# Will this change to a Trainium2 kernel pass its check?

The kernel runs 3 model parts in a row (bertb, ebf, cerebras) on the 8 cores of one Trainium2 chip. It is written with Tile and Bass and kept as a source tree under src/, which a build step joins into one file. The check builds it, runs it in the instruction-level simulator with the race detector on, and compares the outputs with a reference. The source before the change passes.

## The change

~~~diff
--- a/src/bertb/attend.py
+++ b/src/bertb/attend.py
@@ -31,15 +31,15 @@
     nc.vector.wait_ge(att["mx"], 3 * g + 3)
     if g >= 8:
         nc.vector.wait_ge(att["rw"], g - 7)
-    softmax.neg_max(nc, k.t["nm"][0:m, g % 8 : g % 8 + 1], k.t["pm"][0:m, 3 * g % 12 : 3 * g % 12 + 3], att["nm"])
+    softmax.neg_max(nc, k.t["nm"][0:m, g % 8, 64:65], k.t["pm"][0:m, 3 * g % 12 : 3 * g % 12 + 3], att["nm"])
 def turn(k, c, u):
     nc, att = k.nc, k.s.att
     m, g = units(c)[u][1], unit0(c) + u
     nc.tensor.wait_ge(att["nm"], g + 1)
     if u == 0 and c >= 2:
         nc.tensor.wait_ge(att["mv"], c - 1)
-    row = k.arena.bank(mix_bank(c), 1, m, 128 * u, row0=64)
-    nc.tensor.matmul(row, k.t["nm"][0:m, g % 8 : g % 8 + 1], k.t["ident"][0:m, 0:m], start=True, stop=True).then_inc(att["rw"], 1)
+    rows = k.arena.bank(mix_bank(c), 128, m, 128 * u)
+    nc.tensor.matmul(rows, k.t["nm"][0:m, g % 8], k.t["ident"][0:m, 0:m], start=True, stop=True).then_inc(att["rw"], 1)
 def row_copy(k, c):
     head, q0, nq = CHUNKS[c]
     k.nc.scalar.wait_ge(k.s.att["rw"], unit0(c + 1))
--- a/src/bertb/attend_order.py
+++ b/src/bertb/attend_order.py
@@ -29,6 +29,7 @@
     nc.vector.wait_ge(s.pe, n.pe)
     for edge in (slice(0, 4), slice(T - SEG0 + 4, T - SEG0 + 12)):
         nc.vector.memset(k.t["mixa"][:, edge], 0.0)
+    y.wait(nc.vector, project.columns(k, y))
     for j, piece in enumerate(PIECES[:EARLY]):
         run(k, (attend.score, *piece))
         if j % 2:
--- a/src/bertb/ffn.py
+++ b/src/bertb/ffn.py
@@ -111,10 +111,12 @@
             op = accumulate(k.nc, halves(k, i, DOWN[i])[b], [(t["hidT"][:, h, COLS[i]], part)], start=False, stop=h == 23)
         if h == 23 or (i == 0 and h % 6 == 5):
             y.up("pe", op)
-    def run(self, late_pads):
+    def run(self, late_pads, following):
         k, y, self.late_pads = self.k, self.y, late_pads
         for step, i, h in FLOW[3:]:
-            if step in ("project", "turn"):
+            if step == "next":
+                following()
+            elif step in ("project", "turn"):
                 getattr(self, step)(i)
             else:
                 getattr(self, step)(i, h)
--- a/src/bertb/plan.py
+++ b/src/bertb/plan.py
@@ -20,7 +20,6 @@
         ("own", [120, 2, D], BF16, 67136),
         ("gm_bm", [120, 2, D], BF16, 70208),
         ("pm", [128, 12], F32, 73280),
-        ("nm", [128, 16], BF16, 73344),
         ("bkq", [128, 3], F32, 73376),
         ("y0a", [128, 384], BF16, 73568),
         ("y0b", [120, D], BF16, 75104),
@@ -30,6 +29,7 @@
         ("mixa", [64, PAD - SEG0 + 4], BF16, 4096),
         ("send", [128, 8, LOC], BF16, 6688),
         ("rinv", [64, 512], F32, 9632),
+        ("nm", [128, 8, 128], BF16, 11712),
     ]
     ffn = [
         ("zhat1", [120, D], BF16, 13824),
@@ -43,6 +43,7 @@
     return hid | A.table(arena, A.WORK, A.END, first + over_xs + ffn)
 PROJECT_AT = 20
 TURN_AT, UP_AT = 16, 20
+NEXT_AT = 18
 BESIDE = 12
 def flow():
     out = [("vec", 1, 0), ("project", 1, 0), ("turn", 1, 0)]
@@ -54,12 +55,12 @@
         if x >= UP_AT:
             out += up0[(x - UP_AT) * BESIDE // (48 - UP_AT) : (x - UP_AT + 1) * BESIDE // (48 - UP_AT)]
     for h in range(24):
-        out += up0[BESIDE + h : BESIDE + h + 1] + [("down", 0, h)]
+        out += [("next", 0, 0)] * (h == NEXT_AT) + up0[BESIDE + h : BESIDE + h + 1] + [("down", 0, h)]
     return out
 def raises(step, tile, h):
     if step == "down":
         return int(h % 24 == 23 if tile else h % 6 == 5)
-    return {"vec": 3, "project": 1 + tile, "turn": 2, "up": 1}[step]
+    return {"vec": 3, "project": 1 + tile, "turn": 2, "next": 2, "up": 1}[step]
 PE_PROJECT, PE_ATTEND, PE_VEC = 1, 18, 21
 FLOW, AFTER = flow(), {}
 PE_END = PE_VEC
--- a/src/bertb/project.py
+++ b/src/bertb/project.py
@@ -29,11 +29,13 @@
         tile(k, y, tiles, i)
     heads = {"row": select(k, y, k.t["rows0"][0:1, B_KQV : B_KQV + 576].rearrange("p (i c) -> p i c", i=3), ("row", 48))}
     heads["k"] = select(k, y, k.t["wkqv"][:, 0], ("wk", 32))
+    warm(k, 6, 4)
     columns = biases(k, y, heads["row"])
     heads["q"] = select(k, y, k.t["wkqv"][:, 1], ("wq", 32))
     for engine in (k.nc.scalar, k.nc.vector):
         y.wait(engine, columns)
     chunk(k, y, tiles, 0, 0, heads["k"])
+    warm(k, 6, 3)
     chunk(k, y, tiles, 0, 1, heads["q"])
     for i in range(4, 10):
         tile(k, y, tiles, i)
@@ -126,6 +128,9 @@
     nc.gpsimd.tensor_tensor(halves[0], halves[0], halves[1], ALU.add).then_inc(s.pool, 1)
     nc.gpsimd.memset(k.t["send"][64:128], 0.0).then_inc(s.pool, 1)
     return n._replace(pool=n.pool + 7)
+def columns(k, y):
+    k.nc.vector.wait_ge(k.s.pe, PE_ATTEND)
+    return y.up("dve", k.nc.vector.memset(k.t["nm"][:], 0.0))
 def windows(tensor, first, width):
     rows, cols = tensor.shape
     return bass.AP(tensor, first, [[cols, rows], [32, 24], [1, width]])
--- a/src/ebf/attend.py
+++ b/src/ebf/attend.py
@@ -61,24 +61,26 @@
     def taps(self, g):
         self.done["taps", g] = conv.taps(self.k, self.y, g, 7, self.done["bank7"])
     def project(self, g):
-        self.done["project"] = conv.project(self.k, self.y, g, 7, self.done["bank7"])
+        self.done["project", g] = conv.project(self.k, self.y, g, 7, self.done["bank7"])
     def local(self, g):
-        if g in (0, 1, 2):
+        if g < 3:
             self.done["bank7"] = conv.gate(self.k, self.y, g, 7, self.done["taps", g])
-        elif g == 3:
-            self.done["bank7"] = conv.local(self.k, self.y, 0, 7, self.done["project"])
-    def begin(self, queries, bank4):
-        self.bank4 = bank4
+        elif g < 5:
+            self.done["bank7"] = conv.local(self.k, self.y, g - 3, 7, self.done["project", g - 3])
+    def begin(self, queries, bank4, gained):
+        self.bank4, self.done["bank7"] = bank4, gained
         self.y.wait(self.k.nc.tensor, queries)
         self.score(0)
+        self.taps(0)
         tables.load(self.k, tables.LOG_EXP)
         self.bias(0)
         self.bias(1)
         self.exponential(0)
     def run(self, gained):
         k, y, t = self.k, self.y, self.k.t
-        self.done["bank7"] = gained
-        steps = iter(ATTEND[1:])
+        self.local(0)
+        y.wait(k.nc.tensor, gained)
+        steps = iter(ATTEND[2:])
         for p in range(HEADS // 2 + 1):
             if 0 < p < HEADS // 2:
                 self.bias(2 * p)
@@ -91,7 +93,8 @@
             elif p:
                 self.copy(2 * p - 2)
                 self.copy(2 * p - 1)
-            self.local(p - 1)
+            if p:
+                self.local(p)
             if p < HEADS // 2:
                 self.exponential(2 * p + 1)
             for step, i in steps:
--- a/src/ebf/gate.py
+++ b/src/ebf/gate.py
@@ -72,10 +72,10 @@
         else:
             y.up("act", nc.scalar.activation(out=out, in_=src, func=ACT.Identity, bias=bias[c], scale=gain[c]))
     return y.at("dve"), y.at("pool"), y.at("act")
-def edges(k, y, gained):
-    t = k.t
+def edges(k, y, gained, chunks):
+    u, par = k.t["uT"][:, chunks], k.t["par"]
     y.wait(k.nc.vector, *gained)
     for side, edge in ((2, slice(0, 4)), (3, slice(LOC - 4, LOC))):
-        y.up("dve", k.nc.vector.tensor_scalar(t["uT"][:, :, edge], t["uT"][:, :, edge], t["par"][:, side : side + 1], None, ALU.mult))
+        y.up("dve", k.nc.vector.tensor_scalar(u[:, :, edge], u[:, :, edge], par[:, side : side + 1], None, ALU.mult))
     return y.at("dve")
 
--- a/src/ebf/hand.py
+++ b/src/ebf/hand.py
@@ -8,7 +8,6 @@
     nc.gpsimd.wait_ge(s.tx, 64)
     nc.gpsimd.wait_ge(s.dve, n.dve)
     nc.gpsimd.wait_ge(s.act, n.act)
-    exchange.gather(k, k.dram["y1_all"][:, :], x, "seg2", "R p f -> S (R p) f")
     norm.stats(nc, s, n.dve, halves(x), t["stat"], m, 0, EPS, t["par"], [(s.dve, n.dve), (s.act, n.act)])
     norm.apply(nc, s, n.dve + 4, n.pool + 1, t["xhat3"][:], x, t["stat"], m, 0)
     return n._replace(dve=n.dve + 5, pool=n.pool + 1)
@@ -26,5 +25,6 @@
     nc.gpsimd.wait_ge(s.dve, n.dve + 1)
     to, mine = t["hand_all"][:].rearrange("p r c q -> p r (c q)"), t["hand_own"][:].rearrange("p c q -> p (c q)")
     exchange.gather(k, to, mine, "hand", "R p f -> S p R f")
+    exchange.gather(k, k.dram["y1_all"][:, :], t["y1"][0:m, :], "seg2", "R p f -> S (R p) f")
     return n._replace(dve=n.dve + 1, pe=n.pe + 1)
 
--- a/src/ebf/merge.py
+++ b/src/ebf/merge.py
@@ -2,7 +2,7 @@
 from src.common.mm import accumulate, cols, pair
 from src.common.types import ACT, ALU
 from src.common.vec import column
-from src.ebf import conv, taps
+from src.ebf import taps
 from src.ebf.config import LOC, MID, OWN, near
 from src.ebf.plan import B_MERGE
 def project(k, y):
@@ -21,7 +21,6 @@
     taps.merge(k, y, 8, 12)
     y.wait(nc.scalar, turned[1])
     copied.append(y.up("act", nc.scalar.copy(flat(1), k.arena.bank16(1, 128, 3 * LOC))))
-    conv.local(k, y, 1, 5, conv.project(k, y, 1, 5, copied[0]))
     stream.arrived(nc.tensor, k.s, w)
     y.wait(nc.tensor, *copied)
     done = []
--- a/src/ebf/norm_in.py
+++ b/src/ebf/norm_in.py
@@ -9,7 +9,7 @@
     norm.stats(nc, s, y.n.dve, halves(x), t["stat"], LOC, 16, EPS, t["par"])
     norm.apply(nc, s, y.n.dve + 4, y.n.pool + 1, t["xhat"][:], x, t["stat"], LOC, 16)
     y.add(dve=5, pool=1)
-    y.wait(nc.tensor, y.at("dve"))
+    y.wait(nc.tensor, y.at("dve"), y.at("act"))
     transpose.to_psum(nc, s, k.arena, t["xhat"], t["ident"], LOC, (0, 1))
     y.add(pe=2)
     nc.vector.wait_ge(s.pe, y.n.pe - 1)
--- a/src/ebf/plan.py
+++ b/src/ebf/plan.py
@@ -5,20 +5,19 @@
 from src.common.types import BF16, F32
 from src.ebf.config import D, LOC, MID, OWN
 def attend_flow():
-    out = [("score", 0)]
+    out, local = [("score", 0), ("taps", 0)], [("taps", 1), ("taps", 2), ("project", 0), ("project", 1)]
     for p in range(6):
         out += [("product", 2 * p - 2)] * (p > 0) + [("turn", 2 * p)] + [("score", p + 1)] * (p < 5)
-        out += [(("taps", p), ("project", 0))[p == 3]] * (p < 4) + [("product", 2 * p - 1)] * (p > 0) + [("turn", 2 * p + 1)]
+        out += local[p : p + 1] + [("product", 2 * p - 1)] * (p > 0) + [("turn", 2 * p + 1)]
     return out + [("product", 10), ("product", 11)]
-PE_NORM = before.PE_END
-PE_KEYS = PE_NORM + 2
+PE_KEYS = before.PE_END
 PE_GATE = PE_KEYS + 8
 PE_QUERIES = PE_GATE + 27
 PE_ATTEND = PE_QUERIES + 6
 ATTEND = attend_flow()
 AFTER = {step: PE_ATTEND + i + 1 for i, step in enumerate(ATTEND)}
 PE_PROJECT = PE_ATTEND + len(ATTEND)
-PE_MERGE = PE_PROJECT + 9
+PE_MERGE = PE_PROJECT + 8
 PE_NORM_M = PE_MERGE + 5
 PE_UP = PE_NORM_M + 3
 PE_DOWN = PE_UP + 12
@@ -88,7 +87,7 @@
         bias(1),
     ]
     for b in range(2):
-        out.append(Unit(f"ebf_out{b}", [128, 6, D], by_chunks(rows("out", D * b, D * b + D), 3), PE_PROJECT + 3))
+        out.append(Unit(f"ebf_out{b}", [128, 6, D], by_chunks(rows("out", D * b, D * b + D), 3), AFTER["project", 1]))
     out.append(Unit("ebf_o", [128, 6, D], by_chunks(w("o", 0, D), 3), PE_MERGE))
     for b in range(2):
         out.append(Unit(f"ebf_merge{b}", [128, 6, D], by_chunks(rows("merge", D * b, D * b + D), 3), PE_NORM_M))
--- a/src/schedule.py
+++ b/src/schedule.py
@@ -37,8 +37,7 @@
             pid = consts.index(k)
             k.u.update(stream.place(arena, bertb_plan.units(ins) + ebf_plan.units(ins, dram["pbpad"], pid) + cer_plan.units(ins, pid)))
             first += [u.tensor[:] for u in k.u.values()]
-            n = bertb(k, pid)
-            n = ebf(k, n, pid)
+            n = ebf(k, *bertb(k, pid), pid)
         store(nc, tc, pid, [(outs[0][:, :], dram["y0"][:, :])])
         last = [x[:] for name, x in late.items() if name != "y2_all0"] + [t[name][:] for name in cer_plan.FROM_BEFORE]
         last += [u.tensor[:] for u in k.u.values() if u.name.startswith("cerebras")] + [arena.psum[:], dram["y1_all"][:]]
@@ -81,9 +80,12 @@
     stream.load(nc, s, units[2:upto])
     nc.sync.wait_ge(s.keys, exchange.ARRIVED)
     stream.load(nc, s, units[upto:])
-    flow.run(x1_pads)
-    n = norms.norm_m1(k, y.n, [bertb_plan.AFTER["down", 1, x] for x in (23, 47)])
-    return taps.select(k, n)
+    marks = []
+    def following():
+        y.n = taps.select(k, norms.norm_m1(k, y.n, [bertb_plan.AFTER["down", 1, x] for x in (23, 47)]))
+        marks.extend(norm_in.emit(k, y))
+    flow.run(x1_pads, following)
+    return y, marks
 def early_loads(k, pid):
     early = [u for u in k.u.values() if not u.after]
     step = lambda lo, hi: stream.load(k.nc, k.s, early[lo:hi])
@@ -98,10 +100,8 @@
     cer_load.columns(k, pid)
     load.own_last(k, pid)
     step(8, 11)
-def ebf(k, n, pid):
-    y = Tally(k, n)
-    h_a, h_g = norm_in.emit(k, y)
-    keys, values = ebf_project.keys_values(k, y, h_a)
+def ebf(k, y, normed, pid):
+    keys, values = ebf_project.keys_values(k, y, normed[0])
     ready = y.n.dve
     ebf_project.send(k, y, keys, values)
     n = y.n
@@ -117,9 +117,9 @@
     queries = y.at("act")
     gained = gate.gains(k, y, scaled)
     attention = ebf_attend.Attention(k, y, rows)
-    attention.begin(queries, scaled)
+    attention.begin(queries, scaled, gate.edges(k, y, gained[:1], slice(0, 7)))
     taps.late_pads(k, y, gained)
-    attention.run(gate.edges(k, y, gained))
+    attention.run(gate.edges(k, y, gained, slice(7, 12)))
     exchange.grant(k, "hand_free", dve=y.n.dve)
     output.send(k, y.n)
     y.n = cer_load.zero(k, y.n)
~~~

## Review

The change moves tile nm into the attention overlay at 11712, reorders the ebf steps and moves norm_in before the end of flow.run. Which tiles and offsets does src/bertb/plan.py set around nm?

~~~text
$ cat -n src/bertb/plan.py | sed -n '1,80p'
1	from concourse import bass
2	from src.bertb.config import D, HALF, LOC, SEG0, T, WIDE
3	from src.common import arena as A
4	from src.common.stream import Unit, by_chunks
5	from src.common.types import BF16, F32
6	PAD = T + 8
7	def tensors(arena):
8	    first = [
9	        ("xs", [128, 10, D], BF16, 0),
10	        ("xT", [128, 6, PAD], BF16, 15360),
11	        ("wkqv", [128, 3, 6, 192], BF16, 30816),
12	        ("ka", [128, T], BF16, 42336),
13	        ("kb", [128, T], BF16, 44896),
14	        ("qa", [128, T], BF16, 47456),
15	        ("qbn", [64, PAD], BF16, 50016),
16	        ("qb", [128, 8 * HALF], BF16, 52608),
17	        ("vab", [128, 10, 2, 128], BF16, 54080),
18	        ("recv", [128, 8, WIDE], BF16, 59200),
19	        ("rows0", [128, 2112], BF16, 62272),
20	        ("own", [120, 2, D], BF16, 67136),
21	        ("gm_bm", [120, 2, D], BF16, 70208),
22	        ("pm", [128, 12], F32, 73280),
23	        ("nm", [128, 16], BF16, 73344),
24	        ("bkq", [128, 3], F32, 73376),
25	        ("y0a", [128, 384], BF16, 73568),
26	        ("y0b", [120, D], BF16, 75104),
27	    ]
28	    over_xs = [
29	        ("pt", [128, 4, 512], BF16, 0),
30	        ("mixa", [64, PAD - SEG0 + 4], BF16, 4096),
31	        ("send", [128, 8, LOC], BF16, 6688),
32	        ("rinv", [64, 512], F32, 9632),
33	    ]
34	    ffn = [
35	        ("zhat1", [120, D], BF16, 13824),
36	        ("gm_bm0", [128, 2, 384], BF16, 33856),
37	        ("x1T", [128, 6, WIDE], BF16, 55616),
38	        ("tmp1", [120, D], F32, 57920),
39	        ("tmp0", [128, 384], F32, 62752),
40	        ("zhat0", [128, 384], BF16, 67136),
41	    ]
42	    hid = A.table(arena, A.DIAG, A.WORK, [("hidT", [128, 24, WIDE], BF16, 21504)])
43	    return hid | A.table(arena, A.WORK, A.END, first + over_xs + ffn)
44	PROJECT_AT = 20
45	TURN_AT, UP_AT = 16, 20
46	BESIDE = 12
47	def flow():
48	    out = [("vec", 1, 0), ("project", 1, 0), ("turn", 1, 0)]
49	    up0 = [("up", 0, h) for h in range(24)]
50	    for h in range(24):
51	        out += [("project", 0, 0)] * (h == PROJECT_AT) + [("up", 1, h)]
52	    for x in range(48):
53	        out += [("turn", 0, 0)] * (x == TURN_AT) + [("down", 1, x)]
54	        if x >= UP_AT:
55	            out += up0[(x - UP_AT) * BESIDE // (48 - UP_AT) : (x - UP_AT + 1) * BESIDE // (48 - UP_AT)]
56	    for h in range(24):
57	        out += up0[BESIDE + h : BESIDE + h + 1] + [("down", 0, h)]
58	    return out
59	def raises(step, tile, h):
60	    if step == "down":
61	        return int(h % 24 == 23 if tile else h % 6 == 5)
62	    return {"vec": 3, "project": 1 + tile, "turn": 2, "up": 1}[step]
63	PE_PROJECT, PE_ATTEND, PE_VEC = 1, 18, 21
64	FLOW, AFTER = flow(), {}
65	PE_END = PE_VEC
66	for item in FLOW:
67	    PE_END += raises(*item)
68	    AFTER[item] = PE_END
69	ATT = {"sc": 48, "mx": 48, "nm": 16, "rw": 16, "rc": 5, "st": 50, "ex": 50, "av": 50, "mv": 5}
70	B_KQV, B_O, B_DOWN = 0, 576, 1344
71	def units(ins):
72	    wo, up, down = ins["bertb_w_o"], ins["bertb_w_up"], ins["bertb_w_down"]
73	    lo, hi = slice(0, 64), slice(64, 128)
74	    out = []
75	    for h in range(2):
76	        a = bass.AP(wo, 128 * h * D, [[D, 64], [192 * D, 4], [1, D]])
77	        b = bass.AP(wo, 64 * D, [[D, 64], [192 * D, 4], [1, D]])
78	        out.append(Unit(f"bertb_wo{h}", [128, 4, D], [(lo, a), (hi, b)], AFTER["project", 0, 0]))
79	    for b in range(4):
80	        src = up[:, 768 * b : 768 * b + 768].rearrange("(k p) n -> p k n", p=128)
~~~

Lines 9 to 42 of src/bertb/plan.py show xs at 0 to 15360, rinv from 9632 to 11680, and zhat1 from 13824; the diff puts the new nm from 11712 to 13760 (8 x 128 x 2 bytes = 2048), so nm overlays xs only there. Hazards: nm against late xs readers, and unwritten nm columns in a Tensor stationary. Who reads xs, and what does PE_ATTEND cover?

~~~text
$ cat -n src/bertb/project.py | sed -n '1,80p'
1	from concourse import bass
2	from src.bertb.config import HALF, HEAD, SEG0, T
3	from src.bertb.plan import B_KQV, PE_ATTEND
4	from src.common import tables
5	from src.common.mm import accumulate, warm
6	from src.common.tally import Tally
7	from src.common.types import ACT, ALU, U32
8	CHUNKS = ((0, 512), (512, 512), (1024, 256))
9	ON_ACT = (1, 3, 5, 7)
10	def frames(k, n):
11	    nc, s, t = k.nc, k.s, k.t
12	    nc.gpsimd.wait_ge(s.pool, n.pool)
13	    for name in ("qa", "ka", "kb", "qb"):
14	        nc.gpsimd.memset(t[name][64:128, :], 0.0).then_inc(s.pool, 1)
15	    nc.gpsimd.wait_ge(s.pool, n.pool + 4)
16	    for head in range(2):
17	        nc.gpsimd.memset(t["vab"][:, :, head, HEAD:], 1.0).then_inc(s.pool, 1)
18	    nc.gpsimd.wait_ge(s.pool, n.pool + 6)
19	    for name in ("ka", "kb"):
20	        nc.gpsimd.memset(t[name][64:65, :], 1.0).then_inc(s.pool, 1)
21	    return n._replace(pool=n.pool + 8)
22	def emit(k, n):
23	    y = Tally(k, n)
24	    tables.load(k, tables.LOG_EXP)
25	    k.nc.tensor.wait_ge(k.s.pool, 4)
26	    warm(k, 6, 5)
27	    tiles = {}
28	    for i in range(4):
29	        tile(k, y, tiles, i)
30	    heads = {"row": select(k, y, k.t["rows0"][0:1, B_KQV : B_KQV + 576].rearrange("p (i c) -> p i c", i=3), ("row", 48))}
31	    heads["k"] = select(k, y, k.t["wkqv"][:, 0], ("wk", 32))
32	    columns = biases(k, y, heads["row"])
33	    heads["q"] = select(k, y, k.t["wkqv"][:, 1], ("wq", 32))
34	    for engine in (k.nc.scalar, k.nc.vector):
35	        y.wait(engine, columns)
36	    chunk(k, y, tiles, 0, 0, heads["k"])
37	    chunk(k, y, tiles, 0, 1, heads["q"])
38	    for i in range(4, 10):
39	        tile(k, y, tiles, i)
40	    chunk(k, y, tiles, 1, 0)
41	    select(k, y, k.t["wkqv"][:, 2], ("wv", 32))
42	    chunk(k, y, tiles, 1, 1)
43	    chunk(k, y, tiles, 2, 0)
44	    chunk(k, y, tiles, 2, 1)
45	    assert y.n.pe == PE_ATTEND
46	    return y.n
47	def select(k, y, w, arrived):
48	    rows, i, _ = w.shape
49	    k.nc.vector.wait_ge(k.s.first[arrived[0]], arrived[1])
50	    mask = k.t["par"][0:rows, 0:1].bitcast(U32).unsqueeze(1).broadcast_to([rows, i, 64])
51	    y.wait(k.nc.vector, y.at("dve"))
52	    return y.up("dve", k.nc.vector.copy_predicated(w[:, :, 0:64], mask, w[:, :, 128:192]))
53	def biases(k, y, row):
54	    nc, t = k.nc, k.t
55	    y.wait(nc.tensor, row)
56	    for j in range(2):
57	        op = nc.tensor.matmul(
58	            k.arena.bank(7, 128, 1, j), t["rows0"][:, B_KQV + 192 * j : B_KQV + 192 * j + 128], t["ones"][:, 0:1], start=True, stop=True
59	        )
60	    y.wait(nc.vector, y.up("pe", op))
61	    y.up("dve", nc.vector.tensor_copy(t["bkq"][:, 0:2], k.arena.bank(7, 128, 2)))
62	    return y.up("dve", nc.vector.tensor_scalar(t["bkq"][:, 2:3], k.arena.bank(7, 128, 1, 1), 0.125, None, ALU.mult))
63	def tile(k, y, tiles, i):
64	    nc, t = k.nc, k.t
65	    bank = i % 4
66	    nc.tensor.wait_ge(k.s.first[f"x{i // 2}"], 16)
67	    if i >= 4:
68	        y.wait(nc.tensor, tiles[i - 4])
69	    for c in range(6):
70	        op = nc.tensor.transpose(k.arena.bank16(bank, 128, 128, 128 * c), t["xs"][:, i, 128 * c : 128 * c + 128], t["ident"][:])
71	    there = y.up("pe", op)
72	    src = k.arena.bank16(bank, 128, 768).rearrange("p (c q) -> p c q", c=6)
73	    dst = t["xT"][:, :, 128 * i : 128 * i + 128]
74	    if i in ON_ACT:
75	        y.wait(nc.scalar, there)
76	        tiles[i] = y.up("act", nc.scalar.copy(dst, src))
77	    else:
78	        y.wait(nc.vector, there)
79	        tiles[i] = y.up("dve", nc.vector.tensor_copy(dst, src))
80	def chunk(k, y, tiles, c, j, weights=None):
~~~

Which banks and rows does turn write in src/bertb/attend.py, and which rows does row_copy read?

~~~text
$ cat -n src/bertb/attend.py | sed -n '1,80p'
1	from concourse import bass
2	from src.bertb.config import SEG0, T
3	from src.common import softmax
4	from src.common.mm import accumulate
5	from src.common.types import ACT, ALU, AX
6	CHUNKS = (("a", 512, 512), ("a", 1024, 256), ("b", 256, 480), ("a", 0, 512), ("b", 0, 256))
7	KEYS = ((0, 512), (512, 512), (1024, 256))
8	N_KEY = T // 128
9	N_UNIT = sum(-(-q // 128) for _, _, q in CHUNKS)
10	RING = 4
11	def units(c):
12	    _, q0, nq = CHUNKS[c]
13	    return [(q0 + u, min(128, nq - u)) for u in range(0, nq, 128)]
14	def unit0(c):
15	    return sum(len(units(i)) for i in range(c))
16	def mix_bank(c):
17	    return 7 - c % 2
18	def score(k, c, u, piece):
19	    nc, att = k.nc, k.s.att
20	    head, (q, m) = CHUNKS[c][0], units(c)[u]
21	    key, n = KEYS[piece]
22	    j = 3 * (unit0(c) + u) + piece
23	    ps = k.arena.bank(j % 3, m, n)
24	    pair = (k.t[f"q{head}"][:, q : q + m], k.t[f"k{head}"][:, key : key + n])
25	    accumulate(nc, ps, [pair], after=(att["mx"], j - 2) if j >= 3 else None).then_inc(att["sc"], 1)
26	    nc.vector.wait_ge(att["sc"], j + 1)
27	    nc.vector.tensor_reduce(k.t["pm"][0:m, j % 12 : j % 12 + 1], ps, AX.X, ALU.max).then_inc(att["mx"], 1)
28	def negate(k, c, u):
29	    nc, att = k.nc, k.s.att
30	    m, g = units(c)[u][1], unit0(c) + u
31	    nc.vector.wait_ge(att["mx"], 3 * g + 3)
32	    if g >= 8:
33	        nc.vector.wait_ge(att["rw"], g - 7)
34	    softmax.neg_max(nc, k.t["nm"][0:m, g % 8 : g % 8 + 1], k.t["pm"][0:m, 3 * g % 12 : 3 * g % 12 + 3], att["nm"])
35	def turn(k, c, u):
36	    nc, att = k.nc, k.s.att
37	    m, g = units(c)[u][1], unit0(c) + u
38	    nc.tensor.wait_ge(att["nm"], g + 1)
39	    if u == 0 and c >= 2:
40	        nc.tensor.wait_ge(att["mv"], c - 1)
41	    row = k.arena.bank(mix_bank(c), 1, m, 128 * u, row0=64)
42	    nc.tensor.matmul(row, k.t["nm"][0:m, g % 8 : g % 8 + 1], k.t["ident"][0:m, 0:m], start=True, stop=True).then_inc(att["rw"], 1)
43	def row_copy(k, c):
44	    head, q0, nq = CHUNKS[c]
45	    k.nc.scalar.wait_ge(k.s.att["rw"], unit0(c + 1))
46	    k.nc.scalar.copy(k.t[f"q{head}"][64:65, q0 : q0 + nq], k.arena.bank(mix_bank(c), 1, nq, row0=64)).then_inc(k.s.att["rc"], 1)
47	def turned(k, e):
48	    nc, att = k.nc, k.s.att
49	    c, i = e // N_KEY, e % N_KEY
50	    head, q0, nq = CHUNKS[c]
51	    if i == 0:
52	        nc.tensor.wait_ge(att["rc"], c + 1)
53	    keys, queries = k.t[f"k{head}"][:, 128 * i : 128 * i + 128], k.t[f"q{head}"][:, q0 : q0 + nq]
54	    accumulate(nc, k.arena.bank(3 + e % 3, 128, nq), [(keys, queries)], after=(att["ex"], e - 2) if e >= 3 else None).then_inc(att["st"], 1)
55	def exponential(k, c, i):
56	    nc, att = k.nc, k.s.att
57	    nq, e = CHUNKS[c][2], N_KEY * c + i
58	    nc.scalar.wait_ge(att["st"], e + 1)
59	    if e >= RING:
60	        nc.scalar.wait_ge(att["av"], e - RING + 1)
61	    nc.scalar.activation(out=k.t["pt"][:, e % RING, 0:nq], in_=k.arena.bank(3 + e % 3, 128, nq), func=ACT.Exp).then_inc(att["ex"], 1)
62	def product(k, c, i):
63	    nc, att = k.nc, k.s.att
64	    head, _, nq = CHUNKS[c]
65	    e = N_KEY * c + i
66	    values, exps = k.t["vab"][:, i, "ab".index(head), :], k.t["pt"][:, e % RING, 0:nq]
67	    accumulate(
68	        nc, k.arena.bank(mix_bank(c), 128, nq), [(values, exps)], start=i == 0, stop=i == N_KEY - 1, after=(att["ex"], e + 1)
69	    ).then_inc(att["av"], 1)
70	def log_sum(k, y, c):
71	    nc, att, t = k.nc, k.s.att, k.t
72	    nq = CHUNKS[c][2]
73	    nc.scalar.wait_ge(att["av"], N_KEY * (c + 1))
74	    if c:
75	        nc.scalar.wait_ge(att["mv"], c)
76	    return y.up("act", nc.scalar.activation(out=t["rinv"][:, 0:nq], in_=k.arena.bank(mix_bank(c), 64, nq, row0=64), func=ACT.Ln))
77	def inverse(k, y, c, log):
78	    rinv = k.t["rinv"][:, 0 : CHUNKS[c][2]]
79	    y.wait(k.nc.scalar, log)
80	    return y.up("act", k.nc.scalar.activation(out=rinv, in_=rinv, func=ACT.Exp, scale=-1.0))
~~~

The moved call to norm_in.emit in the middle of flow.run is a further hazard, for banks and for semaphore counts. The following step now runs at h == 18 of the last down loop. What does src/bertb/ffn.py do with y, PE counts, banks and engines?

~~~text
$ cat -n src/bertb/ffn.py | sed -n '1,80p'
1	from src.bertb import norms
2	from src.bertb.config import LOC, WIDE
3	from src.bertb.plan import AFTER, ATT, B_DOWN, B_O, FLOW, PE_END
4	from src.common import hidden, stream, vec
5	from src.common.mm import accumulate, cols, pair
6	from src.common.types import ACT
7	from src.common.vec import column
8	from src.ebf import taps
9	COLS = (slice(0, 64), slice(64, WIDE))
10	TOKENS = (slice(0, 64), slice(64, LOC))
11	PROJECT, UP, DOWN = (1, 0), ((3, 5, 0, 2), (3, 4, 5, 0)), (4, 6)
12	EARLY = 6
13	def halves(k, i, bank):
14	    if i:
15	        return [pair(k.arena, bank, 128)[:, b] for b in range(2)]
16	    return [k.arena.bank(bank, 64, 384, row0=64 * b) for b in range(2)]
17	def pads(k, y):
18	    y.wait(k.nc.gpsimd, y.at("pool"))
19	    for name in ("recv", "hidT"):
20	        y.up("pool", k.nc.gpsimd.memset(k.t[name][:, :, LOC:], 0.0))
21	def late_pads(k, y):
22	    y.wait(k.nc.gpsimd, (k.s.pe, AFTER["turn", 1, 0]))
23	    return [y.up("pool", k.nc.gpsimd.memset(ap, 0.0)) for ap in (k.t["x1T"][:, :, LOC:], k.t["rows1"][:])]
24	class Flow:
25	    def __init__(self, k, y, pads):
26	        self.k, self.y, self.pads, self.free, self.there, self.bias = k, y, pads, {}, {}, cols(k.t["vec"], column("bertb_b_up"), 24)
27	    def beside(self):
28	        k, y = self.k, self.y
29	        out = {35: [self.vec], 37: [lambda: self.residual(1)], 42: [lambda: self.project(1)]}
30	        for c in range(EARLY):
31	            out.setdefault(36 + c, []).append(lambda c=c: taps.gate(k, y, c, c + 1))
32	        return out
33	    def vec(self):
34	        k, y = self.k, self.y
35	        k.nc.tensor.wait_ge(k.s.att["mx"], ATT["mx"])
36	        y.n = vec.transpose(k.nc, k.s, y.n, k.arena, k.t["vec_rows"], k.t["ident"], k.t["vec"], 2)
37	        self.free[2] = y.at("dve")
38	        taps.query_bias(k, y)
39	    def residual(self, i):
40	        k, t = self.k, self.k.t
41	        k.nc.tensor.wait_ge(k.s.first["own"], 64)
42	        k.nc.tensor.wait_ge(k.s.first["rows0"], 32)
43	        rows, m = ((64, 64), (120, 128))[i]
44	        for b, ps in enumerate(halves(k, i, PROJECT[i])):
45	            accumulate(k.nc, ps, [(t["ident"][0:rows, 0:m], t["own"][0:rows, i, 384 * b : 384 * b + 384])], stop=False)
46	        for b, ps in enumerate(halves(k, i, PROJECT[i])):
47	            accumulate(k.nc, ps, [(t["ones"][:, 0:m], t["rows0"][:, B_O + 384 * b : B_O + 384 * b + 384])], start=False, stop=False)
48	    def project(self, i):
49	        k, y, t = self.k, self.y, self.k.t
50	        wo = [k.u[f"bertb_wo{h}"] for h in range(2)]
51	        if i:
52	            for w in wo:
53	                stream.arrived(k.nc.tensor, k.s, w)
54	            y.wait(k.nc.tensor, self.pads)
55	        else:
56	            self.residual(0)
57	        for sem in (("mix0b", "mix0c"), ("mix0a",))[i]:
58	            k.nc.tensor.wait_ge(k.s.rx[sem], 16)
59	        marks, ps = [], halves(k, i, PROJECT[i])
60	        for r, b in [(r, b) for b in range(2) for r in range(8)] if i else [(r, b) for r in range(8) for b in range(2)]:
61	            w = wo[r % 2].tensor[:, r // 2, 384 * b : 384 * b + 384]
62	            op = accumulate(k.nc, ps[b], [(t["recv"][:, r, COLS[i]], w)], start=False, stop=r == 7)
63	            if r == 7 and (i or b):
64	                marks.append(y.up("pe", op))
65	        self.there["normed", i] = norms.norm_a1(k, y, marks) if i else norms.norm_a0(k, y)
66	    def turn(self, i):
67	        k, y = self.k, self.y
68	        self.there["x1T", i] = (norms.turn0, norms.turn1)[i](k, y, self.there["normed", i])
69	        self.free[2] = self.there["x1T", i][0]
70	        if i:
71	            self.free |= dict.fromkeys((3, 4, 5), (k.s.att["ex"], ATT["ex"]))
72	            self.free[0] = self.there["normed", 1][1]
73	    def up(self, i, h):
74	        k, y, t = self.k, self.y, self.k.t
75	        w = k.u[f"bertb_up{h // 6}"]
76	        if h == 0:
77	            y.wait(k.nc.tensor, *self.there["x1T", i])
78	        if i and h % 6 == 0:
79	            stream.arrived(k.nc.tensor, k.s, w)
80	        bank = UP[i][h % 4]
~~~

Where are the mix reads of the bank, and where is mv incremented?

~~~text
$ cat -n src/bertb/attend.py | sed -n '80,120p'
80	    return y.up("act", k.nc.scalar.activation(out=rinv, in_=rinv, func=ACT.Exp, scale=-1.0))
81	def mix(k, y, c, inverse):
82	    nc, att, t = k.nc, k.s.att, k.t
83	    head, q0, nq = CHUNKS[c]
84	    num, rinv = k.arena.bank(mix_bank(c), 64, nq), t["rinv"][:, 0:nq]
85	    y.wait(nc.vector, inverse)
86	    by = lambda ap: ap
87	    if head == "a" and q0:
88	        out = t["mixa"][:, q0 - SEG0 + 4 : q0 - SEG0 + 4 + nq]
89	    elif q0 == 0:
90	        out = t["send"][0:64, :, 0:64] if head == "a" else t["send"][64:128, :, bass.ds(k.regs["half"] * 32, 32)]
91	        by = lambda ap: ap.rearrange("p (r q) -> p r q", r=8)
92	    else:
93	        out = t["send"][64:128, :, 64:].rearrange("p r (g q) -> p g r q", g=3)[:, :, :, bass.ds(k.regs["half"] * 20, 20)]
94	        by = lambda ap: ap.rearrange("p (g r q) -> p g r q", g=3, r=8)
95	    nc.vector.tensor_tensor(out, by(num), by(rinv), ALU.mult).then_inc(att["mv"], 1)
~~~

The first part of src/bertb/ffn.py left open what up, down and the final steps wait on. Which banks and which pe counts do they use around down 0 at h == 18?

~~~text
$ cat -n src/bertb/ffn.py | sed -n '80,130p'
80	        bank = UP[i][h % 4]
81	        ps = k.arena.bank(bank, 128, (64, 120)[i])
82	        weights = lambda c: w.tensor[:, c, 128 * (h % 6) : 128 * (h % 6) + 128]
83	        pairs = [(weights(c), t["x1T"][:, c, TOKENS[i]]) for c in range(6)]
84	        hidden.chunk(k, ps, pairs, self.free[bank], y.n.pe + 1, t["hidT"][:, h, TOKENS[i]], ACT.Gelu_apprx_tanh, self.bias[h])
85	        y.add(pe=1, act=1)
86	        self.free[bank] = self.there["hid", i, h] = y.at("act")
87	    def down_bias(self, i):
88	        k, t = self.k, self.k.t
89	        m = (64, 128)[i]
90	        if i:
91	            k.nc.tensor.wait_ge(k.s.att["mv"], ATT["mv"])
92	            self.y.wait(k.nc.tensor, self.late_pads)
93	        else:
94	            self.y.wait(k.nc.tensor, self.free[DOWN[0]])
95	        for b, ps in enumerate(halves(k, i, DOWN[i])):
96	            accumulate(k.nc, ps, [(t["ones"][:, 0:m], t["rows0"][:, B_DOWN + 384 * b : B_DOWN + 384 * b + 384])], stop=False)
97	        for c in range(3):
98	            for b, ps in enumerate(halves(k, i, DOWN[i])):
99	                accumulate(k.nc, ps[:, 128 * c : 128 * c + 128], [(t["x1T"][:, 3 * b + c, COLS[i]], t["ident"][:])], start=False, stop=False)
100	    def down(self, i, h):
101	        k, y, t = self.k, self.y, self.k.t
102	        if h == 0:
103	            self.down_bias(i)
104	        each, h = ([h // 24] if i else [0, 1]), h % 24
105	        w = k.u[f"bertb_down{h // 6}"]
106	        if each == [0] and h % 6 == 0:
107	            stream.arrived(k.nc.tensor, k.s, w)
108	        y.wait(k.nc.tensor, self.there["hid", i, h])
109	        for b in each:
110	            part = w.tensor[:, h % 6, 384 * b : 384 * b + 384]
111	            op = accumulate(k.nc, halves(k, i, DOWN[i])[b], [(t["hidT"][:, h, COLS[i]], part)], start=False, stop=h == 23)
112	        if h == 23 or (i == 0 and h % 6 == 5):
113	            y.up("pe", op)
114	    def run(self, late_pads):
115	        k, y, self.late_pads = self.k, self.y, late_pads
116	        for step, i, h in FLOW[3:]:
117	            if step in ("project", "turn"):
118	                getattr(self, step)(i)
119	            else:
120	                getattr(self, step)(i, h)
121	            if (step, i, h) == ("up", 1, 12):
122	                taps.gate(k, y, EARLY, 12)
123	        assert y.n.pe == PE_END
~~~

The ebf tiles may share bytes with bertb tiles still live while the last down steps run. Where does src/ebf/plan.py place its tiles?

~~~text
$ cat -n src/ebf/plan.py | sed -n '1,80p'
1	from concourse import bass
2	from src.bertb import plan as before
3	from src.common import arena as A
4	from src.common.stream import Unit, by_chunks
5	from src.common.types import BF16, F32
6	from src.ebf.config import D, LOC, MID, OWN
7	def attend_flow():
8	    out = [("score", 0)]
9	    for p in range(6):
10	        out += [("product", 2 * p - 2)] * (p > 0) + [("turn", 2 * p)] + [("score", p + 1)] * (p < 5)
11	        out += [(("taps", p), ("project", 0))[p == 3]] * (p < 4) + [("product", 2 * p - 1)] * (p > 0) + [("turn", 2 * p + 1)]
12	    return out + [("product", 10), ("product", 11)]
13	PE_NORM = before.PE_END
14	PE_KEYS = PE_NORM + 2
15	PE_GATE = PE_KEYS + 8
16	PE_QUERIES = PE_GATE + 27
17	PE_ATTEND = PE_QUERIES + 6
18	ATTEND = attend_flow()
19	AFTER = {step: PE_ATTEND + i + 1 for i, step in enumerate(ATTEND)}
20	PE_PROJECT = PE_ATTEND + len(ATTEND)
21	PE_MERGE = PE_PROJECT + 9
22	PE_NORM_M = PE_MERGE + 5
23	PE_UP = PE_NORM_M + 3
24	PE_DOWN = PE_UP + 12
25	PE_HAND = PE_DOWN + 2
26	PE_END = PE_HAND + 2
27	B_V, B_MERGE, B_DOWN = 0, 768, 1536
28	PB = 1552
29	def tensors(arena):
30	    diagonals = A.table(arena, A.DIAG, A.WORK, [("dg7", [128, 12, 7, 128], BF16, 0), ("dg3", [128, 12, 3, 128], BF16, 21504)])
31	    return diagonals | A.table(
32	        arena, A.WORK, A.END,
33	        [
34	            ("rows1", [128, 2304], BF16, 0),
35	            ("mixn", [128, D], BF16, 4608),
36	            ("mixT1", [128, 6, LOC], BF16, 6144),
37	            ("aT", [128, 12, LOC], BF16, 9632),
38	            ("uT", [128, 12, LOC], BF16, 12512),
39	            ("cT", [128, 12, LOC], BF16, 15392),
40	            ("sq", [128, 12, LOC], BF16, 18272),
41	            ("mean_g", [128, LOC], F32, 21152),
42	            ("var_g", [LOC, 2], F32, 21632),
43	            ("diag_g", [LOC, LOC], F32, 27840),
44	            ("gated", [128, 12, MID], BF16, 22112),
45	            ("pairT", [128, 12, MID], BF16, 24576),
46	            ("mT", [128, 12, 128], BF16, 15392),
47	            ("ones_f", [128, 128], F32, 74592),
48	            ("prob", [128, 2, D], BF16, 29344),
49	            ("probT", [128, 2, 6, 128], BF16, 32416),
50	            ("key_all", [128, 8, 6, OWN], BF16, 35648),
51	            ("value_all", [128, 6, D], BF16, 44864),
52	            ("xhat", [LOC, D], BF16, 54080),
53	            ("haT", [128, 6, LOC], BF16, 55616),
54	            ("hgT", [128, 6, LOC], BF16, 57056),
55	            ("key_own", [128, 6, OWN], BF16, 58496),
56	            ("value_own", [OWN, D], BF16, 59648),
57	            ("qT", [128, 6, 128], BF16, 61184),
58	            ("x2", [OWN, D], BF16, 65792),
59	            ("xhat2", [OWN, D], BF16, 67328),
60	            ("h2T", [128, 6, OWN], BF16, 68864),
61	            ("hid1T", [128, 12, 128], BF16, 18464),
62	            ("y1", [OWN, D], BF16, 61184),
63	            ("hand_all", [128, 8, 6, 32], BF16, 62720),
64	            ("max_sum", [LOC, 24], F32, 28320),
65	            ("biased", [LOC, 2, D], F32, 62720),
66	            ("sel", [LOC, 128], BF16, 74336),
67	            ("ha_own", [128, 6, 128], BF16, 68672),
68	            ("xhat3", [32, D], BF16, 54080),
69	            ("hand_own", [128, 6, 32], BF16, 58496),
70	        ],
71	    )
72	def units(ins, pbpad, pid):
73	    w = lambda name, c0, c1: ins[f"ebf_w_{name}"][:, c0:c1].rearrange("(k p) n -> p k n", p=128)
74	    rows = lambda name, r0, r1: ins[f"ebf_w_{name}"][r0:r1, :].rearrange("(k p) n -> p k n", p=128)
75	    def bias(b):
76	        window = lambda q, r, n: bass.AP(pbpad, pid * -32 + (224 + 256 * q + r + 6 * b * PB), [[1, n], [PB, 6], [1, D]])
77	        parts = [(slice(40 * q + r, 40 * q + r + n), window(q, r, n)) for q in range(3) for r, n in ((0, 32), (32, 8))]
78	        return Unit(f"ebf_bias{b}", [LOC, 6, D], parts, AFTER[(("score", 3), ("turn", 11))[b]])
79	    part = lambda b, done, *own: Unit(f"ebf_in{b}", [128, 6, D], by_chunks(w("in", D * b, D * b + D), 3), PE_GATE + done, *own)
80	    values, attended = before.PE_VEC, before.AFTER["turn", 1, 0]
~~~

The norm_in emission is moved ahead of six down steps. Which banks and waits does src/ebf/norm_in.py use, and which memory does it write?

~~~text
$ cat -n src/ebf/norm_in.py | sed -n '1,40p'
1	from src.common import norm, transpose
2	from src.common.mm import cols, halves
3	from src.common.vec import column
4	from src.ebf.config import EPS, LOC
5	def emit(k, y):
6	    nc, s, t = k.nc, k.s, k.t
7	    x = t["y0b"][:]
8	    y.wait(nc.vector, y.at("dve"))
9	    norm.stats(nc, s, y.n.dve, halves(x), t["stat"], LOC, 16, EPS, t["par"])
10	    norm.apply(nc, s, y.n.dve + 4, y.n.pool + 1, t["xhat"][:], x, t["stat"], LOC, 16)
11	    y.add(dve=5, pool=1)
12	    y.wait(nc.tensor, y.at("dve"))
13	    transpose.to_psum(nc, s, k.arena, t["xhat"], t["ident"], LOC, (0, 1))
14	    y.add(pe=2)
15	    nc.vector.wait_ge(s.pe, y.n.pe - 1)
16	    nc.scalar.wait_ge(s.pe, y.n.pe)
17	    marks = []
18	    for out, g, b in (("haT", "ebf_g_a", "ebf_b_a"), ("hgT", "ebf_g_g", "ebf_b_g")):
19	        outs = [t[out][:, c, :] for c in range(6)]
20	        gain, bias = cols(t["vec"], column(g), 6), cols(t["vec"], column(b), 6)
21	        transpose.out_dve(nc, s, k.arena, outs, gain, bias, LOC, 0)
22	        transpose.out_act(nc, s, k.arena, outs, gain, bias, LOC, 1)
23	        y.add(dve=3, act=3)
24	        marks.append((y.at("dve"), y.at("act")))
25	    return marks
~~~

The attention of ebf is reordered: taps 0 in begin, local steps moved earlier. How does src/ebf/attend.py order banks 4 to 7 and the done marks?

~~~text
$ cat -n src/ebf/attend.py | sed -n '1,80p'
1	from src.common import softmax, stream, tables
2	from src.common.mm import accumulate, warm
3	from src.common.types import ALU
4	from src.ebf import conv, taps
5	from src.ebf.config import HEAD, HEADS, LOC
6	from src.ebf.plan import ATTEND, PE_PROJECT
7	MOST = 3.0e38
8	class Attention:
9	    def __init__(self, k, y, rows):
10	        self.k, self.y, self.rows, self.done = k, y, rows, {}
11	    def scores(self, h):
12	        return self.k.arena.bank(2 * (h % 2), 128, 768)
13	    def score(self, pair):
14	        k, y, t = self.k, self.y, self.k.t
15	        if pair:
16	            y.wait(k.nc.tensor, self.done["biased", 2 * pair - 1])
17	        if pair == 0:
18	            k.nc.tensor.wait_ge(k.s.rx["key"], 16)
19	        for g in range(3):
20	            for h in (2 * pair, 2 * pair + 1):
21	                rows = slice(64 * (h % 2), 64 * (h % 2) + 64)
22	                keys = t["key_all"][rows, :, pair, 32 * g : 32 * g + 32]
23	                ps = self.scores(h)[:, 256 * g : 256 * g + 256]
24	                op = accumulate(k.nc, ps, [(t["qT"][rows, pair, :], keys)], start=g != 1, stop=g != 0)
25	        self.done["score", pair] = y.up("pe", op)
26	    def bias(self, h):
27	        k, y, t = self.k, self.y, self.k.t
28	        unit = k.u[f"ebf_bias{h // 6}"]
29	        if h % 6 == 0:
30	            stream.arrived(k.nc.vector, k.s, unit)
31	        y.wait(k.nc.vector, self.done["score", h // 2], *([self.done["exp", h - 2]] if h >= 2 else []))
32	        out, least, scores = t["biased"][:, h % 2, :], t["max_sum"][:, h : h + 1], self.scores(h)[0:LOC]
33	        self.done["biased", h] = y.up("dve", softmax.biased_neg_max(k.nc, out, least, scores, unit.tensor[:, h % 6, :], MOST))
34	    def exponential(self, h):
35	        k, y, t = self.k, self.y, self.k.t
36	        y.wait(k.nc.scalar, self.done["biased", h], *([self.done["turn", h - 2]] if h >= 2 else [self.rows]))
37	        neg, total = t["max_sum"][:, h : h + 1], t["max_sum"][:, 12 + h : 13 + h]
38	        self.done["exp", h] = y.up("act", softmax.exponential_of_negated(k.nc, t["prob"][0:LOC, h % 2, :], t["biased"][:, h % 2, :], neg, total))
39	    def turn(self, h):
40	        k, y, t = self.k, self.y, self.k.t
41	        y.wait(k.nc.tensor, self.done["exp", h], self.done["copy", h - 2] if h >= 2 else self.bank4)
42	        for g in range(6):
43	            keys = t["prob"][:, h % 2, 256 * (g // 2) : 256 * (g // 2) + 256].rearrange("p (n a) -> p a n", a=2)[:, g % 2]
44	            op = k.nc.tensor.transpose(self.turned(h)[:, 128 * g : 128 * g + 128], keys, t["ident"][:])
45	        self.done["turn", h] = y.up("pe", op)
46	    def turned(self, h):
47	        return self.k.arena.bank16(4 + h % 2, 128, 768)
48	    def copy(self, h):
49	        k, y = self.k, self.y
50	        engine = k.nc.scalar if h % 2 else k.nc.vector
51	        y.wait(engine, self.done["turn", h], *([self.done["product", h - 2]] if h >= 2 else []))
52	        dst = k.t["probT"][:, h % 2].rearrange("p g q -> p (g q)")
53	        self.done["copy", h] = y.up("act", engine.copy(dst, self.turned(h))) if h % 2 else y.up("dve", engine.tensor_copy(dst, self.turned(h)))
54	    def product(self, h):
55	        k, y, t = self.k, self.y, self.k.t
56	        if h == 0:
57	            k.nc.tensor.wait_ge(k.s.rx["val"], 16)
58	        y.wait(k.nc.tensor, self.done["copy", h], *([self.done["bank7"]] if h == 8 else []))
59	        pairs = [(t["probT"][:, h % 2, g, :], t["value_all"][:, g, HEAD * h : HEAD * h + HEAD]) for g in range(6)]
60	        self.done["product", h] = y.up("pe", accumulate(k.nc, k.arena.bank(6, 128, HEAD, HEAD * h), pairs))
61	    def taps(self, g):
62	        self.done["taps", g] = conv.taps(self.k, self.y, g, 7, self.done["bank7"])
63	    def project(self, g):
64	        self.done["project"] = conv.project(self.k, self.y, g, 7, self.done["bank7"])
65	    def local(self, g):
66	        if g in (0, 1, 2):
67	            self.done["bank7"] = conv.gate(self.k, self.y, g, 7, self.done["taps", g])
68	        elif g == 3:
69	            self.done["bank7"] = conv.local(self.k, self.y, 0, 7, self.done["project"])
70	    def begin(self, queries, bank4):
71	        self.bank4 = bank4
72	        self.y.wait(self.k.nc.tensor, queries)
73	        self.score(0)
74	        tables.load(self.k, tables.LOG_EXP)
75	        self.bias(0)
76	        self.bias(1)
77	        self.exponential(0)
78	    def run(self, gained):
79	        k, y, t = self.k, self.y, self.k.t
80	        self.done["bank7"] = gained
~~~

The conv steps move between merge and attention. What do the functions of src/ebf/conv.py wait on, and which tiles, weights and banks do they use?

~~~text
$ grep -rnE . src/ebf/conv.py
1:from src.common import stream
2:from src.common.mm import accumulate, cols
3:from src.common.types import ALU
4:from src.common.vec import column
5:from src.ebf.config import MID, NEAR, TAPS
6:def taps(k, y, g, bank, ready):
7:    nc, t = k.nc, k.t
8:    y.wait(nc.tensor, ready)
9:    for c in range(4 * g, 4 * g + 4):
10:        u = t["uT"][:, c, :].rearrange("p (g q) -> p g q", g=3)
11:        op = accumulate(nc, k.arena.bank(bank, 128, MID, MID * (c % 4)), [(t["dg7"][:, c, j, :], u[:, :, j : j + NEAR]) for j in range(TAPS)])
12:    return y.up("pe", op)
13:def gate(k, y, g, bank, there):
14:    t = k.t
15:    y.wait(k.nc.vector, there)
16:    chunks = slice(4 * g, 4 * g + 4)
17:    a = t["aT"][:, chunks, :].rearrange("p c (g q) -> p c g q", g=3)[:, :, :, 3:37]
18:    conv = k.arena.bank(bank, 128, 4 * MID).rearrange("p (c g q) -> p c g q", c=4, g=3)
19:    return y.up("dve", k.nc.vector.tensor_tensor(t["gated"][:, chunks, :].rearrange("p c (g q) -> p c g q", g=3), a, conv, ALU.mult))
20:def project(k, y, g, bank, gated):
21:    y.wait(k.nc.tensor, gated)
22:    for b in range(2):
23:        stream.arrived(k.nc.tensor, k.s, k.u[f"ebf_out{b}"])
24:    for m in range(3 * g, 3 * g + 3):
25:        w = lambda c: k.u[f"ebf_out{c // 6}"].tensor[:, c % 6, 128 * m : 128 * m + 128]
26:        op = accumulate(k.nc, k.arena.bank(bank, 128, MID, MID * (m % 3)), [(w(c), k.t["gated"][:, c, :]) for c in range(12)])
27:    return y.up("pe", op)
28:def local(k, y, g, bank, there):
29:    bias = cols(k.t["vec"], column("ebf_b_out"), 6)
30:    y.wait(k.nc.vector, there)
31:    for m in range(3 * g, 3 * g + 3):
32:        y.up("dve", k.nc.vector.tensor_scalar(k.t["pairT"][:, 6 + m, :], k.arena.bank(bank, 128, MID, MID * (m % 3)), bias[m], None, ALU.add))
33:    return y.at("dve")
~~~

conv.py showed taps reading uT and dg7; in src/ebf/attend.py product 8 waits bank7. The unit ebf_out now ends at AFTER of project 1, within PE_PROJECT. Lines 1 to 80 of src/ebf/plan.py left the unit list open. Which units follow, in which order and with which end counts?

~~~text
$ cat -n src/ebf/plan.py | sed -n '79,110p'
79	    part = lambda b, done, *own: Unit(f"ebf_in{b}", [128, 6, D], by_chunks(w("in", D * b, D * b + D), 3), PE_GATE + done, *own)
80	    values, attended = before.PE_VEC, before.AFTER["turn", 1, 0]
81	    out = [
82	        Unit("ebf_k", [128, 6, D], by_chunks(w("k", 0, D), 3), PE_KEYS + 7),
83	        part(2, 6, (A.WORK + 15392, values)),
84	        part(3, 12, (A.WORK + 24608, values)),
85	        Unit("ebf_v", [128, 6, D], by_chunks(w("v", 0, D), 3), PE_GATE, (A.WORK + 4608, attended)),
86	        bias(0), part(0, 19), part(1, 26),
87	        Unit("ebf_q", [128, 6, D], by_chunks(w("q", 0, D), 3), PE_ATTEND),
88	        bias(1),
89	    ]
90	    for b in range(2):
91	        out.append(Unit(f"ebf_out{b}", [128, 6, D], by_chunks(rows("out", D * b, D * b + D), 3), PE_PROJECT + 3))
92	    out.append(Unit("ebf_o", [128, 6, D], by_chunks(w("o", 0, D), 3), PE_MERGE))
93	    for b in range(2):
94	        out.append(Unit(f"ebf_merge{b}", [128, 6, D], by_chunks(rows("merge", D * b, D * b + D), 3), PE_NORM_M))
95	    for b in range(2):
96	        out.append(Unit(f"ebf_up{b}", [128, 6, D], by_chunks(w("mup", D * b, D * b + D), 3), PE_UP + 6 * b + 6))
97	    for b in range(2):
98	        out.append(Unit(f"ebf_down{b}", [128, 6, D], by_chunks(rows("mdown", D * b, D * b + D), 3), PE_HAND))
99	    return out
~~~

The first edges call waits only for gained[:1] and covers chunks 0 to 6, while taps 0 reads chunks 0 to 3 and writes bank 7. Which engine scales which uT chunk, and which bank does each stage of src/ebf/gate.py read?

~~~text
$ cat -n src/ebf/gate.py | sed -n '1,80p'
1	from src.common import hidden, stream
2	from src.common.mm import accumulate, cols
3	from src.common.types import ACT, ALU
4	from src.common.vec import column
5	from src.ebf.config import CH, EPS, LOC
6	ORDER = tuple(range(12, 24)) + tuple(range(12))
7	SUM_AT, VAR_AT = 13, 20
8	def up(k, n, ready, bank4):
9	    nc, s, t = k.nc, k.s, k.t
10	    bias = cols(t["vec"], column("ebf_b_in"), 24)
11	    for i, h in enumerate(ORDER):
12	        if i == SUM_AT:
13	            sum_channels(k, n, bank4)
14	            center(k, n)
15	        if i == VAR_AT:
16	            variance(k, n)
17	        w = k.u[f"ebf_in{h // 6}"]
18	        if h % 6 == 0:
19	            stream.arrived(nc.tensor, s, w)
20	        if i < 4:
21	            nc.tensor.wait_ge(s.dve, ready)
22	            nc.tensor.wait_ge(s.act, n.act)
23	        ps, free = k.arena.bank(i % 4, 128, LOC), (s.act, n.act + i - 3) if i >= 4 else None
24	        weights = lambda c: w.tensor[:, c, 128 * (h % 6) : 128 * (h % 6) + 128]
25	        dst = t["uT"][:, h - 12, :] if h >= 12 else t["aT"][:, h, :]
26	        pairs, pe = [(weights(c), t["hgT"][:, c, :]) for c in range(6)], n.pe + i + 1 + (i >= SUM_AT) + (i >= VAR_AT)
27	        hidden.chunk(k, ps, pairs, free, pe, dst, ACT.Gelu_apprx_tanh, bias[h])
28	    return n._replace(pe=n.pe + 26, act=n.act + 24, dve=n.dve + 5, pool=n.pool + 1)
29	def sum_channels(k, n, bank4):
30	    k.nc.tensor.wait_ge(k.s.act, n.act + 12)
31	    k.nc.tensor.wait_ge(k.s.dve, bank4)
32	    ones = k.t["ones"][:, 0:128]
33	    accumulate(k.nc, k.arena.bank(4, 128, LOC), [(ones, k.t["uT"][:, c, :]) for c in range(12)]).then_inc(k.s.pe, 1)
34	def everywhere(stat):
35	    return stat.unsqueeze(1).broadcast_to([128, 12, LOC])
36	def center(k, n):
37	    nc, s, t = k.nc, k.s, k.t
38	    nc.vector.wait_ge(s.pe, n.pe + SUM_AT + 1)
39	    nc.vector.tensor_scalar(t["mean_g"][:], k.arena.bank(4, 128, LOC), 1.0 / CH, None, ALU.mult).then_inc(s.dve, 1)
40	    nc.vector.wait_ge(s.dve, n.dve + 1)
41	    nc.vector.tensor_tensor(t["cT"][:], t["uT"][:], everywhere(t["mean_g"][:]), ALU.subtract).then_inc(s.dve, 1)
42	    nc.vector.wait_ge(s.dve, n.dve + 2)
43	    nc.vector.tensor_tensor(t["sq"][:], t["cT"][:], t["cT"][:], ALU.mult).then_inc(s.dve, 1)
44	def variance(k, n):
45	    nc, s, t = k.nc, k.s, k.t
46	    nc.tensor.wait_ge(s.dve, n.dve + 3)
47	    var = k.arena.bank(5, LOC, 1)
48	    accumulate(nc, var, [(t["sq"][:, c, :], t["ones"][:, 0:1]) for c in range(12)]).then_inc(s.pe, 1)
49	    nc.vector.wait_ge(s.pe, n.pe + VAR_AT + 2)
50	    nc.vector.tensor_scalar(t["var_g"][:, 0:1], var, 1.0 / CH, EPS, ALU.mult, ALU.add).then_inc(s.dve, 1)
51	    nc.gpsimd.wait_ge(s.dve, n.dve + 4)
52	    nc.gpsimd.tensor_tensor(t["var_g"][:, 1:2], t["var_g"][:, 0:1], t["par"][0:LOC, 4:5], ALU.pow).then_inc(s.pool, 1)
53	    nc.vector.wait_ge(s.pool, n.pool + 1)
54	    nc.vector.tensor_scalar(t["diag_g"][:], t["ident"][0:LOC, 0:LOC], t["var_g"][:, 1:2], None, ALU.mult).then_inc(s.dve, 1)
55	def scale(k, y):
56	    nc, t = k.nc, k.t
57	    y.wait(nc.tensor, y.at("dve"))
58	    rstd = k.arena.bank(4, 128, LOC)
59	    y.wait(nc.vector, y.up("pe", accumulate(nc, rstd, [(t["ones_f"][0:LOC, :], t["diag_g"][:])])))
60	    return y.up("dve", nc.vector.tensor_tensor(t["cT"][:], t["cT"][:], everywhere(rstd), ALU.mult))
61	def gains(k, y, scaled):
62	    nc, t = k.nc, k.t
63	    gain, bias = cols(t["vec"], column("ebf_g_s"), 12), cols(t["vec"], column("ebf_b_s"), 12)
64	    for engine in (nc.vector, nc.gpsimd, nc.scalar):
65	        y.wait(engine, scaled)
66	    for c in range(12):
67	        out, src = t["uT"][:, c, :], t["cT"][:, c, :]
68	        if c < 7:
69	            y.up("dve", nc.vector.tensor_scalar(out, src, gain[c], bias[c], ALU.mult, ALU.add))
70	        elif c < 10:
71	            y.up("pool", nc.gpsimd.tensor_scalar(out, src, gain[c], bias[c], ALU.mult, ALU.add))
72	        else:
73	            y.up("act", nc.scalar.activation(out=out, in_=src, func=ACT.Identity, bias=bias[c], scale=gain[c]))
74	    return y.at("dve"), y.at("pool"), y.at("act")
75	def edges(k, y, gained):
76	    t = k.t
77	    y.wait(k.nc.vector, *gained)
78	    for side, edge in ((2, slice(0, 4)), (3, slice(LOC - 4, LOC))):
79	        y.up("dve", k.nc.vector.tensor_scalar(t["uT"][:, :, edge], t["uT"][:, :, edge], t["par"][:, side : side + 1], None, ALU.mult))
80	    return y.at("dve")
~~~

The lines read close the traced hazards on nm, the banks and bank 7; arena.bank, neg_max, merge.emit and warm were not opened. Does the changed kernel pass the check?

## Verdict

1. nm moves to 11712-13760, after rinv (9632+2048=11680) and before zhat1 (13824). The memset waits PE_ATTEND, behind the xs transposes; vector waits for it before neg_max. ebf_v loads there only after turn 1.
2. turn writes 128 rows of bank 6 or 7. From chunk 2 it waits mv c-1, the last reader of the bank; product follows rc. Only column 64 is nonzero, so row 64 is unchanged.
3. norm_in runs before down 0, 18. Transposes use banks 0 and 1. Up 0 uses bank 0, last read by gelu, and not bank 1; the new act wait covers the gelu reads. haT overlays x1T, whose readers precede the transposes on tensor. Down uses bank 4 and hidT. "next" raises pe by 2, matching the plan.
4. taps 0 reads chunks 0-3, scaled on vector, ordered by the first edges; tensor waits for the second edges before taps 1. Bank 7 passes gate, project, local; product 8 waits for local 1, so pairT is likely ordered for merge.
5. ebf_out ends at project 1, its last reader.
6. Still open: merge.emit, warm, neg_max shapes. The weightiest risk, early norm_in against live tiles, comes out closed.

Forecast: passes.

## The check

~~~text
tile_stack_bertb_ebf_cerebras.py: 49 modules, 2320 lines
Relative error of output 0 in the simulator: 3.541e-03
Relative error of output 1 in the simulator: 5.659e-03
Relative error of output 2 in the simulator: 6.470e-03
1 passed
~~~

## What the pass rests on

The check passed with relative errors of 3.541e-03, 5.659e-03 and 6.470e-03. The moved norm_in now emits its transposes before down 0, 18, so the tensor waits that down 0, 18 to 23 carry on their gelu marks no longer come first. Does taking away the added act wait in src/ebf/norm_in.py make bank 0 unsafe?

The wait of tensor on y.at("act") in norm_in guards PSUM bank 0. UP for tile 0 is (3, 5, 0, 2), so up 0, 22 writes bank 0 (22 % 4 = 2) and its gelu reads it on scalar. The transposes now precede down 0, 18 to 23. Without the wait, tensor has waited for gelu 17 through down 0, 17 and for gelu 19 as the free mark of up 0, 23, but not for gelu 22. A transpose then writes bank 0 unordered with that read, a data race.

~~~diff
--- a/src/ebf/norm_in.py
+++ b/src/ebf/norm_in.py
@@ -9,7 +9,7 @@
     norm.stats(nc, s, y.n.dve, halves(x), t["stat"], LOC, 16, EPS, t["par"])
     norm.apply(nc, s, y.n.dve + 4, y.n.pool + 1, t["xhat"][:], x, t["stat"], LOC, 16)
     y.add(dve=5, pool=1)
-    y.wait(nc.tensor, y.at("dve"), y.at("act"))
+    y.wait(nc.tensor, y.at("dve"))
     transpose.to_psum(nc, s, k.arena, t["xhat"], t["ident"], LOC, (0, 1))
     y.add(pe=2)
     nc.vector.wait_ge(s.pe, y.n.pe - 1)
~~~

Data race: the race detector likely reports PSUM bank 0, with the tensor transpose of xhat in norm_in writing against the scalar gelu that reads up 0, 22.

~~~text
tile_stack_bertb_ebf_cerebras.py: 49 modules, 2320 lines
E   concourse.bass_interp.WorkerRaceCondition: Worker process crashed during simulation: 1 (exit code 1), 2 (exit code 1), 3 (exit code 1), 4 (exit code 1), 5 (exit code 1), 6 (exit code 1), 7 (exit code 1), 8 (exit code 1)
E   Worker 1 raised bass_rust.PsumBankConflict: PSUM bank conflict (core 0): PE WRITE(psum) and the earlier Activation READ(psum) both use PSUM bank 0, partitions 0-31, and nothing orders them: the earlier instruction is Activation instruction #135 and engine PE is only synchronized with Activation instructions through #132. Two engines may not access one 2048-byte PSUM bank within the same 32-partition quadrant at the same time, reads included and whether or not their bytes overlap (here partitions 0-127 on Activation and 0-127 on PE): the bank is one single-ported RAM per partition and the hardware does not arbitrate. On trn2 the NEFF runs to completion and NRT reports TRAINIUM_NC_ERROR_TYPE_PSUM_COLLISION (NRT_EXEC_COMPLETED_WITH_ERR, code 1004), a colliding read can return corrupted data and a colliding Activation or DVE write is mostly dropped; measured for every pairing of a PE write, an Activation read or write and a DVE read or write in one block, clean across quadrants and across banks. Order the two with a semaphore wait, or put them on different banks. (neuron-cc's schedul
E   Prior Instruction I-1967 : ACT Activation wait:S[pe]>=81 out=[dt.bfloat16@timed_kernel/hidT_104_set+4224:[[4608, 128], [1, 64]]] in=[dt.float32@psum_set:[[4096, 128], [1, 64]], dt.float32@timed_kernel/vec_97_set+22:[[384, 128], [1, 1]], 1, 0] func=ActivationFunctionType.Gelu_apprx_tanh  update:S[act]++1 layer=timed_kernel
E   Current Instruction I-2035 :  PE Matmult wait:S[dve]>=74 out=[dt.bfloat16@psum_set:[[8192, 128], [1, 120]]] in=[dt.bfloat16@timed_kernel/ident_94_set:[[128, 120], [1, 120]], dt.bfloat16@timed_kernel/xhat_153_set:[[768, 120], [1, 128]]] start_tensor_calc=True stop_tensor_calc=True is_transpose=True tile_size=(128, 128) tile_position=(0, 0)  layer=timed_kernel
E   Prior READ AP: PhysicalAccessPattern(ap=[[4096, 128], [1, 64]], offset=0, dtype=dt.float32, dynamic_ap_info=None, memref='psum', memsetref='psum_set', shape_register=None, bass_ap=None)
E   Current WRITE AP: PhysicalAccessPattern(ap=[[8192, 128], [1, 120]], offset=0, dtype=dt.bfloat16, dynamic_ap_info=None, memref='psum', memsetref='psum_set', shape_register=None, bass_ap=None)
E   Prior Instruction Traceback:
E     File "test_sim_stack_bertb_ebf_cerebras.py", line 1161, in test_tile_stack_bertb_ebf_cerebras
E       _rtest()
E     File "test_sim_stack_bertb_ebf_cerebras.py", line 867, in test_tile_stack_bertb_ebf_cerebras
E       _ret = tile_stack_bertb_ebf_cerebras_kernel(tc, ins, outs)
E     File "src/main.py:15, in tile_stack_bertb_ebf_cerebras_kernel
E       schedule__run(tc, ins, outs)
E     File "src/schedule.py:40, in schedule__run
E       n = schedule__ebf(k, *schedule__bertb(k, pid), pid)
E     File "src/schedule.py:87, in schedule__bertb
E       flow.run(x1_pads, following)
E     File "src/bertb/ffn.py:122, in run
E       getattr(self, step)(i, h)
E     File "src/bertb/ffn.py:84, in up
E       common_hidden__chunk(k, ps, pairs, self.free[bank], y.n.pe + 1, t["hidT"][:, h, bertb_ffn__TOKENS[i]], common_types__ACT.Gelu_apprx_tanh, self.bias[h])
E     File "src/common/hidden.py:6, in common_hidden__chunk
E       nc.scalar.activation(out=out, in_=ps, func=func, bias=bias).then_inc(s.act, 1)
E   Current Instruction Traceback:
E     File "test_sim_stack_bertb_ebf_cerebras.py", line 1161, in test_tile_stack_bertb_ebf_cerebras
E       _rtest()
E     File "test_sim_stack_bertb_ebf_cerebras.py", line 867, in test_tile_stack_bertb_ebf_cerebras
E       _ret = tile_stack_bertb_ebf_cerebras_kernel(tc, ins, outs)
E     File "src/main.py:15, in tile_stack_bertb_ebf_cerebras_kernel
E       schedule__run(tc, ins, outs)
E     File "src/schedule.py:40, in schedule__run
E       n = schedule__ebf(k, *schedule__bertb(k, pid), pid)
E     File "src/schedule.py:87, in schedule__bertb
E       flow.run(x1_pads, following)
E     File "src/bertb/ffn.py:118, in run
E       following()
E     File "src/schedule.py:86, in following
E       marks.extend(ebf_norm_in__emit(k, y))
E     File "src/ebf/norm_in.py:13, in ebf_norm_in__emit
E       common_transpose__to_psum(nc, s, k.arena, t["xhat"], t["ident"], ebf_config__LOC, (0, 1))
E     File "src/common/transpose.py:4, in common_transpose__to_psum
E       op = nc.tensor.transpose(arena.bank16(banks[k // 3], 128, m, m * (k % 3)), x[0:m, 128 * k : 128 * k + 128], ident[0:m, 0:m])
E   (The other workers' errors are in this exception's `raised`, and on stderr.)
1 failed
~~~

## Why

The changed kernel passed. In src/schedule.py, following() emits norm_in before down 0, 18 to 23, and those steps carry tensor waits on gelu 18 to 23. The added wait of tensor on y.at("act") in src/ebf/norm_in.py stands in for them before the transposes of xhat write PSUM bank 0. Without it, the run failed with PsumBankConflict: the gelu of up 0, 22 (hidT offset 4224 = 22 x 192) was Activation instruction #135, while PE was synchronized through #132. The runs do not isolate nm, the bank 7 order, ebf_out or seg2. Here the transposes into bank 0 held when a tensor wait covering gelu 22 came first, from down 0, 22 before the change and from the act wait after it, and failed when neither did.

Read before the verdict: src/bertb/plan.py:1-80, src/bertb/project.py:1-80, src/bertb/attend.py:1-80, src/bertb/ffn.py:1-80, src/bertb/attend.py:80-120, src/bertb/ffn.py:80-130, src/ebf/plan.py:1-80, src/ebf/norm_in.py:1-40, src/ebf/attend.py:1-80, src/ebf/plan.py:79-110, src/ebf/gate.py:1-80.
